# Will this change to a Trainium2 kernel pass its check?

The kernel runs 3 model parts in a row (unet, mamba780, pythia1b) on the 8 cores of one Trainium2 chip. It is written with Tile and Bass and kept as a source tree under src/, which a build step joins into one file. The check builds it, runs it in the instruction-level simulator with the race detector on, and compares the outputs with a reference. The source before the change passes.

## The change

~~~diff
--- a/src/mamba/output.py
+++ b/src/mamba/output.py
@@ -1,8 +1,10 @@
 from src.common.exchange import to_all
 from src.common.kernel import ALU, AXIS, BF
 from src.common.roots import by_act
+from src.common.stream import loaded
 from src.common.turn import columns, turn
 from src.mamba.config import EPS, INNER, LAST
+from src.mamba.plan import L_O
 def residual_rows(k, bank_a, bank_b):
     s, a = k.sb, k.act
     wide, fold, x = bank_a[:].bitcast(BF), bank_b[:].bitcast(BF), s["xrow"]
@@ -24,7 +26,7 @@
     a.copy(s["xres"][:].rearrange("p c t -> p (c t)"), turned).then_inc(k.sem("mo.x"), 1)
 def partial24(k, bank):
     s, pe, a, p = k.sb, k.pe, k.act, k.pool
-    pe.wait_ge(k.sem("w.mo"), 16 * 3)
+    pe.wait_ge(*loaded(k, L_O))
     pe.wait_ge(k.sem("mg.t"), 1)
     for m in range(3):
         for n in range(3):
--- a/src/mamba/plan.py
+++ b/src/mamba/plan.py
@@ -31,8 +31,8 @@
 PLAN += pack("UG", 12288, [("pb2", (P, CH), BF)])
 PLAN += pack("MA", 16992, [("rxs", (96, 3, 512), BF), ("vald3", (P, MINE), BF)])
 FIRST = UNET_LOADS
-L_U, L_UX, L_BC, L_BCX, L_Z, L_ZX, L_KP = range(FIRST, FIRST + 7)
-LOADS = FIRST + 7
+L_U, L_UX, L_BC, L_BCX, L_KP, L_Z, L_ZX, L_O = range(FIRST, FIRST + 8)
+LOADS = FIRST + 8
 def _rows(dst, src):
     by = src.rearrange("(r q) n -> r q n", q=160)
     return [(dst[:, 0:8], src.rearrange("(r q) n -> q r n", q=160)[0:128])] + [(dst[:, 8 + h], by[:, 128 + h : 160 : 2]) for h in range(2)]
@@ -45,13 +45,13 @@
     out = []
     for dst, src in ((wub[:, :, U:BC], mine), (wub[:, :, BC:WIDTH], w["u"][:, 3072:3328]), (k.sb["wz"], w["z"])):
         out += [_rows(dst, src[0:1280]), _extra(dst, src)]
-    return out
+    return out[:4], out[4:]
 def dt_loads(k):
     dst, src = k.sb["wdt"], k.ins["mamba780_w_dt"]
     return _rows(dst, src[0:1280]) + _extra(dst, src)
 def output_loads(k):
     by = k.ins["mamba780_w_o"].rearrange("(m p) n -> p m n", p=128)
-    return [(k.sb["wor"][:, m], by[:, m]) for m in range(3)]
+    return [[(k.sb["wor"][:, m], by[:, m]) for m in range(3)]]
 def vectors(k):
     s, ins = k.sb, {x: k.ins[f"mamba780_{x}"] for x in ("g_a", "taps", "dt_bias", "a_log", "skip", "g_o")}
     g, r = ins["g_a"], s["mvrow"]
--- a/src/pythia/plan.py
+++ b/src/pythia/plan.py
@@ -17,7 +17,7 @@
     ("upb", (P, UP, TOK), F32), ("hid", (P, UP, TOK), BF), ("eye8", (P, 128), BF)])
 PLAN += pack("MA", 0, [("rv", (P, 8, 2 * TOK), F32), ("po", (P, CHUNKS, TOK), F32), ("ysl", (P, 2, TOK), F32),
                           ("y2s", (TOK, HEAD), BF), ("smx", (TOK, 4), F32)])
-L_VP, L_UP0, L_UP1, L_DN0, L_PO, L_DN1 = range(MAMBA_LOADS, MAMBA_LOADS + 6)
+L_VP, L_UP0, L_UP1, L_PO, L_DN0, L_DN1 = range(MAMBA_LOADS, MAMBA_LOADS + 6)
 def _thirds(dst, src, cuts):
     return [(dst[:, a:b], src[:, a:b]) for a, b in zip(cuts, cuts[1:])]
 def _rows(x):
--- a/src/pythia/prep.py
+++ b/src/pythia/prep.py
@@ -27,12 +27,12 @@
     v.wait_ge(dv, 3)
     v.scalar_tensor_tensor(rot[:, 0:32], eye[0:64, 32:64], sin[0:64], rot[:, 0:32], ALU.mult, ALU.add).then_inc(dv, 1)
     v.scalar_tensor_tensor(rot[:, 32:64], eye[0:64, 0:32], sin[0:64], rot[:, 32:64], ALU.mult, ALU.add).then_inc(dv, 1)
-def keys(k, banks, spare):
+def keys(k, groups, banks, spare):
     s, pe, a, kp, ka = k.sb, k.pe, k.act, k.sem("pk.pe"), k.sem("pk.ac")
     pe.wait_ge(ring(k, L_KP), TURN * (L_KP // RING + 1))
-    for g in range(6):
+    for g in groups:
         m, b0, bank = g // 3, 8 * (g % 3), banks[g % 2][:].bitcast(BF)
-        if g >= 2:
+        if g - groups[0] >= 2:
             pe.wait_ge(ka, g - 1)
         for i in range(8):
             mm = pe.transpose(bank[:, 128 * i : 128 * i + 128], s["kp"][:, b0 + i, 128 * m : 128 * m + 128], s["eye_bf"][:])
--- a/src/schedule.py
+++ b/src/schedule.py
@@ -25,7 +25,6 @@
     conv.block1(k)
     load.late_dmas(k)
     after_gather(k, 0, k.act)
-    stream.issue_by(k.act, k.sem("w.mo"), mamba.output_loads(k))
     prep.dmas(k)
     warm(k, 27, k.ps[7])
     conv.convolve1(k)
@@ -42,29 +41,27 @@
     stream.issue_by(k.pool, k.sem("w.qkv"), pythia.attention(k, "q"))
     conv.block3(k)
     after_gather(k, 2, k.sp)
-    stream.issue(k, mamba.L_U, mamba.loads(k))
-    stream.issue(k, pythia.L_KP, pythia.early(k))
+    first, later = mamba.loads(k)
+    stream.issue(k, mamba.L_U, first + pythia.early(k) + later)
     after_gather(k, 2, k.pool)
     stream.issue_by(k.pool, k.sem("w.dt"), mamba.dt_loads(k))
-    stream.issue_by(k.pool, k.sem("w.qkv"), pythia.attention(k, "v"))
     prep.columns(k, k.ps[7])
     prep.diagonals(k)
     warm(k, 24, k.ps[5])
     attention.run(k, p_prep.dmas)
     conv.send(k, 3, "gB")
+    k.pe.wait_ge(k.sem("un.h"), 8)
+    p_prep.keys(k, range(0, 3), (k.ps[4], k.ps[5]), k.ps[7])
     prep.gains(k)
-    k.pe.wait_ge(k.sem("un.h"), 8)
-    warm(k, 14, k.ps[5])
+    warm(k, 3, k.ps[7])
     output.project(k)
     prep.late_gains(k)
     p_prep.columns(k, k.ps[5])
-    p_prep.keys(k, (k.ps[0], k.ps[1]), k.ps[7])
+    p_prep.keys(k, range(3, 6), (k.ps[0], k.ps[1]), k.ps[7])
 def mamba_stream(k, y0):
     after_gather(k, 4, k.sp)
-    stream.issue(k, pythia.L_VP, pythia.values(k) + pythia.up(k, 0) + pythia.up(k, 1))
+    stream.issue(k, mamba.L_O, mamba.output_loads(k) + pythia.values(k) + pythia.up(k, 0) + pythia.up(k, 1))
     output.own_rows(k, y0)
-    k.sp.wait_ge(k.sem("mj.pe"), 8)
-    stream.issue(k, pythia.L_DN0, pythia.down(k, 0))
 def mamba_layer(k, y0):
     b = k.ps
     k.pe.wait_ge(k.sem("pk.ac"), 6)
@@ -98,7 +95,7 @@
     k.pool.wait_ge(k.sem("mj.pe"), 6)
     rows.residual(k)
     output.send_rows(k, y0)
-    stream.issue_by(k.pool, k.sem("w.qkv"), pythia.attention(k, "k"))
+    stream.issue_by(k.pool, k.sem("w.qkv"), pythia.attention(k, "kv"))
     rows.repeat(k)
     k.pe.wait_ge(k.sem("mf.ac"), 16)
     ssd.link(k, b[7])
@@ -151,7 +148,7 @@
     b = k.ps
     k.sp.wait_ge(k.sem("mj.pe"), 11)
     k.sp.wait_ge(k.sem("mg.r24"), 64)
-    stream.issue(k, pythia.L_PO, pythia.out(k) + pythia.down(k, 1))
+    stream.issue(k, pythia.L_PO, pythia.out(k) + pythia.down(k, 0) + pythia.down(k, 1))
     k.pe.wait_ge(k.sem("mg.t"), 4)
     m_output.sum24(k, b[6])
     rows.partial_pe(k, 2, b[2], (k.sem("mo.x"), 4))
~~~

## Review

The diff splits the calls of keys in src/pythia/prep.py into two groups with banks k.ps[4], k.ps[5] first and the bank k.ps[7] as spare. What do the whole function keys and the functions near it read, write and wait for?

~~~text
$ cat -n src/pythia/prep.py | sed -n '1,75p'
1	from src.common.kernel import ACT, ALU, BF
2	from src.common.stream import RING, TURN, ring
3	from src.common.warm import warm
4	from src.pythia.config import CHUNKS, COS, NROWS, ROT, ROWS, SCALE, SIN, TOK
5	from src.pythia.plan import L_KP
6	NVEC = len(ROWS) + 4
7	def dmas(k):
8	    s, ld, ins = k.sb, k.sem("pp.ld"), k.ins
9	    at = 0
10	    for name, n in ROWS:
11	        k.act.dma_start(out=s["prow"][at : at + n, :], in_=ins[f"pythia1b_{name}"].rearrange("(k p) -> k p", p=128)).then_inc(ld, 16)
12	        at += n
13	    for row, name in ((COS, "cos"), (SIN, "sin")):
14	        for half in (0, ROT):
15	            k.act.dma_start(out=s["prow"][row : row + 1, half : half + ROT], in_=ins[f"pythia1b_{name}"]).then_inc(ld, 16)
16	def columns(k, bank):
17	    s, pe, v, dv = k.sb, k.pe, k.dve, k.sem("pp.dv")
18	    b, eye, rot = bank[:].bitcast(BF), s["eye"], s["rot"]
19	    pe.wait_ge(k.sem("pp.ld"), 16 * NVEC)
20	    pe.transpose(b[:, 0:NROWS], s["prow"][:], s["eye_bf"][0:NROWS, 0:NROWS]).then_inc(k.sem("pp.pe"), 1)
21	    v.wait_ge(k.sem("pp.pe"), 1)
22	    v.tensor_copy(s["pcol"][:], b[:, 0:NROWS]).then_inc(dv, 1)
23	    cos, sin = s["pcol"][:, COS : COS + 1], s["pcol"][:, SIN : SIN + 1]
24	    v.wait_ge(dv, 1)
25	    v.tensor_scalar(sin[32:64], sin[32:64], -1.0, None, ALU.mult).then_inc(dv, 1)
26	    v.tensor_scalar(rot[:], eye[0:64, 0:64], cos[0:64], None, ALU.mult).then_inc(dv, 1)
27	    v.wait_ge(dv, 3)
28	    v.scalar_tensor_tensor(rot[:, 0:32], eye[0:64, 32:64], sin[0:64], rot[:, 0:32], ALU.mult, ALU.add).then_inc(dv, 1)
29	    v.scalar_tensor_tensor(rot[:, 32:64], eye[0:64, 0:32], sin[0:64], rot[:, 32:64], ALU.mult, ALU.add).then_inc(dv, 1)
30	def keys(k, banks, spare):
31	    s, pe, a, kp, ka = k.sb, k.pe, k.act, k.sem("pk.pe"), k.sem("pk.ac")
32	    pe.wait_ge(ring(k, L_KP), TURN * (L_KP // RING + 1))
33	    for g in range(6):
34	        m, b0, bank = g // 3, 8 * (g % 3), banks[g % 2][:].bitcast(BF)
35	        if g >= 2:
36	            pe.wait_ge(ka, g - 1)
37	        for i in range(8):
38	            mm = pe.transpose(bank[:, 128 * i : 128 * i + 128], s["kp"][:, b0 + i, 128 * m : 128 * m + 128], s["eye_bf"][:])
39	        mm.then_inc(kp, 1)
40	        warm(k, 3, spare)
41	        a.wait_ge(kp, g + 1)
42	        a.activation(s["kT"][:, m, b0 : b0 + 8].rearrange("p b s -> p (b s)"), bank, ACT.Copy, scale=SCALE).then_inc(ka, 1)
43	def gains(k):
44	    for i in range(4):
45	        src = k.sb["pcol"][:, CHUNKS * i : CHUNKS * i + CHUNKS].unsqueeze(2).to_broadcast([128, CHUNKS, TOK])
46	        k.dve.tensor_copy(k.sb["pgain"][:, i], src).then_inc(k.sem("pg.dv"), 1)
~~~

keys uses no clear: group g waits for pk.ac at g-1 when g minus the first is 2 or more, writes one of two banks and spare, and ACT writes kT. The first three groups now run before output.project. What stands before and after on PE, ACT, SP and Pool in src/schedule.py, which the diff edits?

~~~text
$ cat -n src/schedule.py | sed -n '1,80p'
1	from concourse import mybir
2	from src.common import arena, stream
3	from src.common.exchange import GAIN, PIECES, arrival, on_rank0_wait, sends_done
4	from src.common.kernel import BF
5	from src.common.warm import warm
6	from src.common.tables import EXP, GELU, SILU, SQRT, load_table
7	from src.mamba import conv as m_conv, decay, gate, norm, output as m_output, plan as mamba, prep, proj, rows, ssd
8	from src.pythia import attention as p_attention, ffn, norm as p_norm, output as p_output, plan as pythia, prep as p_prep, qkv as p_qkv
9	from src.unet import attention, conv, load, output, plan as unet
10	from src.unet.config import TAPS
11	def after_sends(k, n, *engs):
12	    for eng in engs:
13	        eng.wait_ge(k.sem(f"agl{n}"), PIECES)
14	def after_gather(k, n, *engs):
15	    for eng in engs:
16	        eng.wait_ge(arrival(k, n, "B"), 16 * (n // 2 + 1))
17	def unet_layer(k):
18	    load.dmas(k)
19	    stream.issue(k, unet.L_C1, unet.taps(k, 1, TAPS[:2]))
20	    q, key = unet.query_key(k, "q"), unet.query_key(k, "k")
21	    load.turn(k)
22	    prep.columns_begin(k)
23	    rows.squares_begin(k)
24	    prep.masks(k)
25	    conv.block1(k)
26	    load.late_dmas(k)
27	    after_gather(k, 0, k.act)
28	    stream.issue_by(k.act, k.sem("w.mo"), mamba.output_loads(k))
29	    prep.dmas(k)
30	    warm(k, 27, k.ps[7])
31	    conv.convolve1(k)
32	    after_gather(k, 0, k.sp)
33	    stream.issue(k, unet.L_C2, unet.taps(k, 2, TAPS) + q[:1])
34	    conv.block2(k)
35	    after_sends(k, 1, k.sp, k.act)
36	    stream.issue(k, unet.L_K, key[:1] + q[1:] + key[1:])
37	    stream.issue_by(k.act, k.sem("w.v"), unet.value(k))
38	    stream.issue_by(k.act, k.sem("w.o"), unet.out(k))
39	    warm(k, 25, k.ps[0])
40	    conv.convolve2(k)
41	    after_sends(k, 1, k.pool)
42	    stream.issue_by(k.pool, k.sem("w.qkv"), pythia.attention(k, "q"))
43	    conv.block3(k)
44	    after_gather(k, 2, k.sp)
45	    stream.issue(k, mamba.L_U, mamba.loads(k))
46	    stream.issue(k, pythia.L_KP, pythia.early(k))
47	    after_gather(k, 2, k.pool)
48	    stream.issue_by(k.pool, k.sem("w.dt"), mamba.dt_loads(k))
49	    stream.issue_by(k.pool, k.sem("w.qkv"), pythia.attention(k, "v"))
50	    prep.columns(k, k.ps[7])
51	    prep.diagonals(k)
52	    warm(k, 24, k.ps[5])
53	    attention.run(k, p_prep.dmas)
54	    conv.send(k, 3, "gB")
55	    prep.gains(k)
56	    k.pe.wait_ge(k.sem("un.h"), 8)
57	    warm(k, 14, k.ps[5])
58	    output.project(k)
59	    prep.late_gains(k)
60	    p_prep.columns(k, k.ps[5])
61	    p_prep.keys(k, (k.ps[0], k.ps[1]), k.ps[7])
62	def mamba_stream(k, y0):
63	    after_gather(k, 4, k.sp)
64	    stream.issue(k, pythia.L_VP, pythia.values(k) + pythia.up(k, 0) + pythia.up(k, 1))
65	    output.own_rows(k, y0)
66	    k.sp.wait_ge(k.sem("mj.pe"), 8)
67	    stream.issue(k, pythia.L_DN0, pythia.down(k, 0))
68	def mamba_layer(k, y0):
69	    b = k.ps
70	    k.pe.wait_ge(k.sem("pk.ac"), 6)
71	    norm.squares(k)
72	    output.turn_rows(k, b[5])
73	    def aside(k):
74	        proj.dt(k, b[0])
75	        norm.sums(k, b[7])
76	    proj.first(k, (b[3], b[1], b[2]), aside)
77	    decay.steps(k, b[0])
78	    norm.spread(k, b[6])
79	    decay.cumulate(k, b[0])
80	    decay.fades(k, 0, b[7], "mn.dv", 1)
~~~

schedule.py shows k.ps[5] reused at line 60 by p_prep.columns after the new early keys write k.ps[5] (group 1) and k.ps[4] (groups 0, 2); in columns PE waits for pp.ld alone. Hazards: that reuse, banks of output.project at line 58, attention's banks, kT and kp memory, L_ renumbering. Which banks and ACT waits does output.project have?

~~~text
$ cat -n src/unet/output.py | sed -n '1,75p'
1	from src.common.exchange import gather160, to_rank0
2	from src.common.kernel import ALU, BF
3	from src.common.project import folded, pieces
4	from src.common.turn import columns, turn
5	from src.unet.config import BO, CUT, MINE
6	def project(k):
7	    v, s, o, y, g, w, vec = k.dve, k.sb, k.sem("un.o"), k.sem("un.y"), k.sb["gB"], k.sb["wo"], k.sb["vec"]
8	    k.pe.wait_ge(k.sem("w.o"), 16 * 3)
9	    pieces(k, 3, 32, CUT, 512, [(k.ps[2], lambda ch: w[:, ch, 0:128], lambda ch, a, b: g[:, ch, a:b], o)])
10	    folded(k, k.ps[3], lambda ch: w[:, ch, 128:160], lambda ch, j: g[:, ch, 128 * j : 128 * j + 128], o)
11	    v.wait_ge(o, 1)
12	    v.scalar_tensor_tensor(s["x0"][:], k.ps[2][:], vec[:, BO, 0:1], s["xn0"][:], ALU.add, ALU.add).then_inc(y, 1)
13	    v.wait_ge(o, 2)
14	    v.scalar_tensor_tensor(s["x1"][:], k.ps[3][:, 0:128], vec[:, BO, 1:2], s["xn1"][:], ALU.add, ALU.add).then_inc(y, 1)
15	    gather160(k, 4, s["yT"], s["x0"][:, 0:384], s["x1"], CUT, y, 2)
16	def turn_rows(k, bank):
17	    pe, v, s, o, y = k.pe, k.dve, k.sb, k.sem("un.o"), k.sem("un.y")
18	    bank = bank[:].bitcast(BF)
19	    pe.wait_ge(y, 2)
20	    turn(k, zip(columns(bank, 5), [*columns(s["x0"][:], 4), s["x1"][:]])).then_inc(o, 1)
21	    v.wait_ge(o, 3)
22	    v.tensor_copy(s["xt"][:, :, 0:128], bank[:, 0:512].rearrange("p (i c) -> p i c", i=4)).then_inc(y, 1)
23	    v.tensor_copy(s["xt"][:, :, 128:160], bank[:, 512:640].rearrange("p (j c) -> p j c", j=4)).then_inc(y, 1)
24	def rows_view(dram):
25	    return dram.rearrange("(i p) c -> p i c", p=128)
26	def own_rows(k, dram):
27	    k.sp.wait_ge(k.sem("un.y"), 4)
28	    k.sp.dma_start(out=rows_view(dram)[:, :, 0:MINE], in_=k.sb["xt"][:]).then_inc(k.sem("un.own"), 16)
29	def send_rows(k, dram):
30	    k.pool.wait_ge(k.sem("un.y"), 4)
31	    to_rank0(k, lambda r: [(rows_view(dram)[:, :, MINE * r : MINE * r + MINE], k.sb["xt"][:])], "un.rows")
~~~

output.project uses k.ps[2] and k.ps[3] and in these lines makes PE wait for w.o alone; DVE reads the results, ACT is absent. It hands the PE work to pieces and folded of src/common/project.py, imported at line 3. Do they make PE wait for ACT or touch k.ps[5] or k.ps[4] before columns rewrites k.ps[5]?

~~~text
$ cat -n src/common/project.py | sed -n '1,60p'
1	from src.common.exchange import arrival
2	ALL = range(10)
3	def pieces(k, n, value, cut, width, products, aside=None):
4	    def part(product, chunks, a, b, first, last):
5	        bank, lhs, rhs, done = product
6	        for ch in chunks:
7	            mm = k.pe.matmul(bank[:, a:b], lhs(ch), rhs(ch, a, b), start=(first and ch == 0), stop=(last and ch == 7), skip_group_check=True)
8	        if last and done is not None:
9	            mm.then_inc(done, 1)
10	    k.pe.wait_ge(arrival(k, n, "A"), value)
11	    for i, p in enumerate(products):
12	        if aside and aside[0] == i:
13	            aside[1](k)
14	        part(p, range(8), 0, cut, True, False)
15	    k.pe.wait_ge(arrival(k, n, "F"), 2 * value)
16	    for p in products:
17	        part(p, (8, 9), 0, width, False, False)
18	    k.pe.wait_ge(arrival(k, n, "B"), value)
19	    for p in products:
20	        part(p, range(8), cut, width, False, True)
21	def whole(k, bank, lhs, rhs, done):
22	    for ch in ALL:
23	        mm = k.pe.matmul(bank, lhs(ch), rhs(ch), start=(ch == 0), stop=(ch == 9))
24	    mm.then_inc(done, 1)
25	def folded(k, bank, lhs, rhs, done):
26	    for ch in ALL:
27	        for j in range(4):
28	            mm = k.pe.matmul(bank[32 * j : 32 * j + 32, 0:128], lhs(ch), rhs(ch, j), start=(ch == 0), stop=(ch == 9), tile_position=(0, 32 * j))
29	    mm.then_inc(done, 1)
~~~

Before the columns transpose at src/pythia/prep.py line 20, PE must learn that ACT finished reading k.ps[5] for group 1, which is pk.ac at 2. Which lines of src/ wait for or increase pk.ac, pk.pe, pp.ld, pp.pe, and who else waits for un.h?

~~~text
$ grep -rnE '"pk\.|"pp\.|"un\.h"|def late_gains|def warm|def gains|"mo\.x"|"w\.mo"|\(rank' src
src/mamba/output.py:15:        a.copy(by[:, :, 128 + h : 160 : 2], fold[0:LAST, 128 * h : 128 * h + 128].rearrange("p (r c) -> p r c", r=8)).then_inc(k.sem("mo.x"), 1)
src/mamba/output.py:16:    a.wait_ge(k.sem("mo.x"), 2)
src/mamba/output.py:17:    a.copy(x[:, 1280:1536], x[:, 0:256]).then_inc(k.sem("mo.x"), 1)
src/mamba/output.py:21:    pe.wait_ge(k.sem("mo.x"), 3)
src/mamba/output.py:24:    a.copy(s["xres"][:].rearrange("p c t -> p (c t)"), turned).then_inc(k.sem("mo.x"), 1)
src/mamba/output.py:27:    pe.wait_ge(k.sem("w.mo"), 16 * 3)
src/mamba/output.py:64:    v.wait_ge(k.sem("mo.x"), 4)
src/mamba/prep.py:68:def gains(k):
src/mamba/prep.py:77:def late_gains(k):
src/pythia/attention.py:10:    pe.wait_ge(k.sem("pk.ac"), 6)
src/pythia/prep.py:8:    s, ld, ins = k.sb, k.sem("pp.ld"), k.ins
src/pythia/prep.py:17:    s, pe, v, dv = k.sb, k.pe, k.dve, k.sem("pp.dv")
src/pythia/prep.py:19:    pe.wait_ge(k.sem("pp.ld"), 16 * NVEC)
src/pythia/prep.py:20:    pe.transpose(b[:, 0:NROWS], s["prow"][:], s["eye_bf"][0:NROWS, 0:NROWS]).then_inc(k.sem("pp.pe"), 1)
src/pythia/prep.py:21:    v.wait_ge(k.sem("pp.pe"), 1)
src/pythia/prep.py:31:    s, pe, a, kp, ka = k.sb, k.pe, k.act, k.sem("pk.pe"), k.sem("pk.ac")
src/pythia/prep.py:43:def gains(k):
src/schedule.py:28:    stream.issue_by(k.act, k.sem("w.mo"), mamba.output_loads(k))
src/schedule.py:56:    k.pe.wait_ge(k.sem("un.h"), 8)
src/schedule.py:70:    k.pe.wait_ge(k.sem("pk.ac"), 6)
src/schedule.py:141:    rows.spread(k, 2, b[1], (k.sem("mo.x"), 3))
src/schedule.py:157:    rows.partial_pe(k, 2, b[2], (k.sem("mo.x"), 4))
src/common/warm.py:1:def warm(k, n, bank):
src/common/exchange.py:22:def engines(rank):
src/common/exchange.py:23:    mask = get_cc_xor_peer_info(rank, rank).peer_dma_mask
src/unet/conv.py:34:    s, a, h = k.sb, k.act, k.sem("un.h")
src/unet/conv.py:42:    gather160(k, n, k.sb[buf], k.sb["h0"][:], k.sb["h1"], CUT, k.sem("un.h"), 2 * n + 2)
src/unet/conv.py:73:    v.wait_ge(k.sem("un.h"), 2)
src/unet/attention.py:106:    v.tensor_tensor(s[h][:], mixed, s[rec][:], ALU.mult).then_inc(k.sem("un.h"), 1)
~~~

pieces makes PE wait for arrivals of exchange 3 and folded has no wait; neither file names ACT. pk.ac is waited only in keys, at schedule line 70 and src/pythia/attention.py line 10. What do gains and late_gains of src/mamba/prep.py, run between keys and columns, make PE or ACT wait for?

~~~text
$ cat -n src/mamba/prep.py | sed -n '25,90p'
25	    k.pool.affine_select(m, m, pattern=[[0, 4], [1, 128]], compare_op=ALU.is_ge, fill=MASK, base=0, channel_multiplier=-1).then_inc(k.sem("mp.pool"), 1)
26	def columns(k, bank):
27	    s, pe, v, tp, dv = k.sb, k.pe, k.dve, k.sem("mp.pe"), k.sem("mp.dv")
28	    b = bank[:].bitcast(BF)
29	    pe.wait_ge(k.sem("mp.ld"), 16 * (NVEC + 2))
30	    turn(k, [(b[:, 0:17], s["mvrow"][:]), *zip(turned(b[:, 32:52], 5, 4), turned(s["trow"][:], 5))])
31	    pe.matmul(bank[:, 64:82], s["ones_bf"][0:1, :], s["brow3"][:]).then_inc(tp, 1)
32	    v.memset(s["wcol"][:], 1.0)
33	    v.wait_ge(tp, 1)
34	    v.wait_ge(k.sem("mp.pool"), 2)
35	    v.tensor_copy(s["mask4"][:], s["mask_f"][:]).then_inc(dv, 1)
36	    v.tensor_copy(s["gcol"][:], b[:, 0:17]).then_inc(dv, 1)
37	    v.tensor_copy(s["tapc"][:], b[:, 32:52]).then_inc(dv, 1)
38	    v.tensor_copy(s["b18"][:], bank[:, 64:82]).then_inc(dv, 1)
39	    v.wait_ge(dv, 5)
40	    v.tensor_copy(s["skc"][0:64, :], s["b18"][0:64, 12:18:2])
41	    v.tensor_copy(s["skc"][64:128, :], s["b18"][64:128, 13:18:2]).then_inc(dv, 1)
42	    v.wait_ge(dv, 6)
43	    v.memset(s["wcol"][:, 0:1], 2.0)
44	    v.memset(s["wcol"][0:96, 1:2], 2.0)
45	    v.memset(s["wcol"][0:16, 8:10], 2.0)
46	    v.tensor_copy(s["tri_bf"][:], s["tri"][:])
47	    v.tensor_copy(s["pick"][:], s["pickx"][:]).then_inc(dv, 1)
48	def diagonals(k):
49	    s, v = k.sb, k.dve
50	    v.wait_ge(k.sem("mp.dv"), 7)
51	    for i in range(20):
52	        v.tensor_scalar(s["dg"][:, i], s["eye_bf"][:], s["tapc"][:, i : i + 1], None, ALU.mult)
53	    for m in range(3):
54	        mm = v.tensor_scalar(s["dskip"][:, m], s["eye_bf"][:], s["skc"][:, m : m + 1], None, ALU.mult)
55	    mm.then_inc(k.sem("mp.dv"), 1)
56	def scaled(k, eng, name, chunks):
57	    w, done = k.sb[name], k.sem("mp.w" if eng is k.dve else "mp.wa")
58	    for ch in chunks:
59	        col = k.sb["gcol"][:, ch : ch + 1]
60	        if eng is k.dve:
61	            eng.tensor_scalar(w[:, ch], w[:, ch], col, None, ALU.mult).then_inc(done, 1)
62	        else:
63	            eng.activation(w[:, ch], w[:, ch], ACT.Identity, scale=col).then_inc(done, 1)
64	def repeated(k, name):
65	    w = k.sb[name]
66	    for ch, x, rows in FOLD:
67	        k.dve.scalar_tensor_tensor(w[0:rows, ch], w[0:rows, x], k.sb["gcol"][0:rows, x : x + 1], w[0:rows, ch], ALU.mult, ALU.add).then_inc(k.sem("mp.w"), 1)
68	def gains(k):
69	    for eng, loads in ((k.dve, (L_U, L_UX, L_BC, L_BCX)), (k.act, (L_Z, L_ZX))):
70	        for i in loads:
71	            eng.wait_ge(*loaded(k, i))
72	    k.act.wait_ge(k.sem("mp.dv"), 3)
73	    scaled(k, k.dve, "wub", range(10))
74	    scaled(k, k.act, "wz", range(10))
75	    k.dve.wait_ge(k.sem("mp.w"), 10)
76	    repeated(k, "wub")
77	def late_gains(k):
78	    v, w = k.dve, k.sb["wdt"][:, 0:10]
79	    v.wait_ge(k.sem("w.dt"), 16 * 6)
80	    v.tensor_tensor(w, w, k.sb["gcol"][:, 0:10].unsqueeze(2).to_broadcast([128, 10, 6]), ALU.mult).then_inc(k.sem("mp.w"), 1)
81	    v.wait_ge(k.sem("mp.w"), 15)
82	    repeated(k, "wdt")
83	    v.wait_ge(k.sem("mp.wa"), 10)
84	    repeated(k, "wz")
~~~

The arrival waits of pieces could carry an order with ACT only if a send of exchange 3 stands behind ACT's key copies. Who sends and who increments the arrivals A, F and B in src/common/exchange.py, which project.py imports?

~~~text
$ cat -n src/common/exchange.py | sed -n '1,80p'
1	from concourse.replica_groups import get_cc_xor_peer_info
2	from src.common.kernel import CORES
3	PIECES = 64
4	def to_all(k, dst, src, pattern, arrived, local, **sizes):
5	    return k.pool.remote_dma_broadcast_einops(dst, src, remote_sem=arrived, local_sem=local, repeat=pattern, sizes=sizes or None)
6	def deal(k, dst, src, pattern, arrived, local):
7	    return k.pool.remote_dma_broadcast_einops(dst, src, remote_sem=arrived, local_sem=local, rearrange=pattern)
8	def arrival(k, n, piece):
9	    return k.sem(f"ag{n % 2}{piece}")
10	def gather160(k, n, buf, wide, fold, cut, sem, value):
11	    width = wide.shape[1]
12	    js = width // 128
13	    local = k.sem(f"agl{n}")
14	    def straight(piece, a, b):
15	        to_all(k, buf[:, 0:8, a:b], wide[:, a:b], "R p t -> S p R t", arrival(k, n, piece), local)
16	    k.pool.wait_ge(sem, value - 1)
17	    straight("A", 0, cut)
18	    k.pool.wait_ge(sem, value)
19	    for h in range(2):
20	        to_all(k, buf[:, 8 + h, 0:width], fold[h : 32 * js : 2, :], "R (j c) t -> S (R c) (j t)", arrival(k, n, "F"), local, j=js)
21	    straight("B", cut, width)
22	def engines(rank):
23	    mask = get_cc_xor_peer_info(rank, rank).peer_dma_mask
24	    return [e for e in range(16) if mask >> e & 1]
25	GAIN = sum(len(engines(r)) for r in range(1, CORES))
26	def to_rank0(k, moves, sem):
27	    for arm in k.pool.switch_core_id(n=128):
28	        r = arm.logical % CORES
29	        if r == 0:
30	            k.pool.nop()
31	            continue
32	        peer = get_cc_xor_peer_info(arm.logical, r)
33	        assert peer.peer_dma_mask == sum(1 << e for e in engines(r))
34	        todo = moves(r)
35	        for i, (dst, src) in enumerate(todo):
36	            mask = sum(1 << e for e in engines(r)[i :: len(todo)])
37	            k.pool.remote_dma(dst, src, k.sem(sem), k.sem("p2p"), peer.peer_pid, peer.peer_routing_id, mask)
38	def on_rank0_wait(k, sem, value, ready):
39	    for arm in k.pool.switch_core_id(n=128):
40	        if arm.logical % CORES == 0:
41	            k.pool.wait_ge(k.sem(sem), value)
42	        else:
43	            k.pool.nop()
44	    k.pool.nop().then_inc(k.sem(ready), 1)
45	def sends_done(k, calls):
46	    for arm in k.pool.switch_core_id(n=128):
47	        r = arm.logical % CORES
48	        if r:
49	            k.pool.wait_ge(k.sem("p2p"), calls * len(engines(r)))
50	        else:
51	            k.pool.nop()
~~~

Which banks and ACT reads does src/unet/attention.py have?

~~~text
$ cat -n src/unet/attention.py | sed -n '45,124p'
45	    if rt == 0:
46	        pe.wait_ge(ex, 1)
47	        pe.wait_ge(k.sem("un.qa"), 2)
48	        pe.wait_ge(k.sem("un.qd"), 2)
49	    elif rt == 1:
50	        pe.wait_ge(k.sem("un.qd"), 3)
51	    else:
52	        pe.wait_ge(ex, 2 * rt - 1)
53	    r = slice(128 * rt, 128 * rt + 128)
54	    for i, b in enumerate(TURNED[rt % 2]):
55	        mm = scores_t(k, k.ps[b], slice(0, 512), 64 * i, s["k0"][:, r], s["q0"][:], s["mrow"][:])
56	    mm.then_inc(k.sem("un.st"), 1)
57	    if rt == 3:
58	        a.wait_ge(k.sem("un.st"), 5)
59	        a.copy(s["mrowc"][:], k.ps[6][:, 0:256]).then_inc(ex, 1)
60	    a.wait_ge(k.sem("un.st"), 2 + rt if rt < 3 else 6)
61	    for i, b in enumerate(TURNED[rt % 2]):
62	        a.activation(s["pt"][:, i, rt], k.ps[b][:], ACT.Exp).then_inc(ex, 1)
63	def shared(k, pair):
64	    pe, a, s, ex = k.pe, k.act, k.sb, k.sem("un.ex")
65	    pe.wait_ge(ex, 8 if pair == 0 else 10)
66	    for rt in range(2):
67	        for half in range(2):
68	            r = slice(256 * pair + 128 * rt, 256 * pair + 128 * rt + 128)
69	            bank, cols = k.ps[TURNED[pair][half]], slice(256 * rt, 256 * rt + 256)
70	            mm = scores_t(k, bank, cols, 64 * half, s["ks"][:, r], s["qs"][:], s["mrowc"][:])
71	    mm.then_inc(k.sem("un.st"), 1)
72	    a.wait_ge(k.sem("un.st"), 7 + pair)
73	    for half in range(2):
74	        src = k.ps[TURNED[pair][half]][:].rearrange("p (r t) -> p r t", r=2)
75	        a.activation(s["ptc"][:, 2 * pair : 2 * pair + 2, 256 * half : 256 * half + 256], src, ACT.Exp).then_inc(ex, 1)
76	def mix_own(k, rt):
77	    k.pe.wait_ge(k.sem("un.ex"), 2 * rt + 3 if rt < 3 else 10)
78	    if rt == 0:
79	        k.pe.wait_ge(k.sem("un.mx"), 12)
80	    for bank in (0, 1):
81	        for head in range(2):
82	            val = k.sb["ones_bf"][:, 0:64] if bank else k.sb["v0"][:, rt, 64 * head : 64 * head + 64]
83	            mm = k.pe.matmul(k.ps[bank][64 * head : 64 * head + 64, :], val, k.sb["pt"][:, head, rt], start=(rt == 0), stop=(rt == 3),
84	                             tile_position=(0, 64 * head))
85	    if rt == 3:
86	        mm.then_inc(k.sem("un.st"), 1)
87	def mix_shared(k):
88	    k.pe.wait_ge(k.sem("un.ex"), 14)
89	    for rt in range(4):
90	        for bank, val in ((6, k.sb["v0"][:, rt, 128:160]), (7, k.sb["ones_bf"][:, 0:32])):
91	            for j in range(4):
92	                mm = k.pe.matmul(k.ps[bank][32 * j : 32 * j + 32, 0:128], val, k.sb["ptc"][:, rt, 128 * j : 128 * j + 128],
93	                                 start=(rt == 0), stop=(rt == 3), tile_position=(0, 32 * j))
94	    mm.then_inc(k.sem("un.st"), 1)
95	def normalize(k, i):
96	    a, v, s = k.act, k.dve, k.sb
97	    rec, mixed, sums, h = (("rec0", k.ps[0][:], k.ps[1][:], "h0"), ("rec1", k.ps[6][:, 0:128], k.ps[7][:, 0:128], "h1"))[i]
98	    ln = k.sem("un.ln")
99	    a.wait_ge(k.sem("un.st"), 9 + i)
100	    a.activation(s[rec][:], sums, ACT.Ln).then_inc(ln, 1)
101	    a.wait_ge(ln, 1 + 2 * i)
102	    a.activation(s[rec][:], s[rec][:], ACT.Exp, scale=-1.0).then_inc(ln, 1)
103	    v.wait_ge(ln, 2 + 2 * i)
104	    if i == 0:
105	        v.wait_ge(k.sem("agl2"), PIECES)
106	    v.tensor_tensor(s[h][:], mixed, s[rec][:], ALU.mult).then_inc(k.sem("un.h"), 1)
107	def run(k, act_gap):
108	    load_table(k, EXP_LN)
109	    qkv.query_key(k)
110	    qkv.shared_query(k)
111	    qkv.evacuate(k, act_gap)
112	    score(k, 0)
113	    score(k, 1)
114	    qkv.shared_key(k)
115	    score(k, 2)
116	    qkv.value(k, (0, 1))
117	    score(k, 3)
118	    qkv.value(k, (2, 3))
119	    for t in range(4):
120	        maximum(k, t)
121	    qkv.evacuate_value(k)
122	    score(k, 4)
123	    minus_max(k, k.ps[0], ((0, 0, range(4)), (64, 1, range(4))), 8)
124	    k.act.wait_ge(k.sem("un.st"), 1)
~~~

The diff adds L_O, gives L_KP, L_Z, L_ZX and L_DN0 other numbers, and calls loaded with L_O; keys calls ring with L_KP. How does src/common/stream.py turn a load number into a semaphore, a count and a wait?

~~~text
$ cat -n src/common/stream.py | sed -n '1,60p'
1	RING = 8
2	TURN = 48
3	def ring(k, i):
4	    return k.sem(f"w{i % RING}")
5	def loaded(k, i):
6	    return ring(k, i), TURN * (i // RING + 1)
7	def issue(k, first, loads):
8	    for i, parts in enumerate(loads, first):
9	        assert len(parts) == 3
10	        if i >= RING:
11	            k.sp.wait_ge(ring(k, i), TURN * (i // RING))
12	        for dst, src in parts:
13	            k.sp.dma_start(out=dst, in_=src).then_inc(ring(k, i), 16)
14	def issue_by(eng, sem, parts):
15	    for dst, src in parts:
16	        eng.dma_start(out=dst, in_=src).then_inc(sem, 16)
~~~

Exchange 3 is sent by Pool on un.h, the ring waits count 48 per turn, gains makes only DVE and ACT wait, late_gains only DVE: no PE wait for group 1 was found. Open: memory and loads. What do src/pythia/plan.py's placements of kT and kp, attention with kv, and early give?

~~~text
$ cat -n src/pythia/plan.py | sed -n '1,75p'
1	from src.common.arena import pack
2	from src.common.kernel import BF, F32, P
3	from src.mamba.plan import L_KP, LOADS as MAMBA_LOADS
4	from src.pythia.config import CHUNKS, HEAD, NROWS, OWN, TOK, UP
5	PLAN = pack("PK", 0, [("kT", (P, 2, TOK, 128), BF), ("pwq", (P, CHUNKS, HEAD), BF), ("pwk", (P, CHUNKS, HEAD), BF), ("pwv", (P, CHUNKS, HEAD), BF),
6	                      ("vp", (P, TOK, HEAD), BF)])
7	PLAN += pack("MA", 0, [("kp", (P, TOK, HEAD), BF)])
8	PLAN += pack("UW", 0, [("wup", (P, CHUNKS, 128 * UP), BF)])
9	PLAN += [("wdown", (P, UP, 2048), BF, "MW", 0), ("pwo", (P, 2, 2048), BF, "MW", 32768)]
10	PLAN += pack("SPARE", 3584, [("prow", (NROWS, 128), BF), ("pcol", (P, NROWS), F32), ("rot", (64, 64), BF)])
11	PLAN += pack("UA", 1280, [("y2row", (TOK, 2048), BF)])
12	PLAN += pack("UA", 6400, [
13	    ("xT", (P, CHUNKS, TOK), BF), ("ha", (P, CHUNKS, TOK), BF), ("hm", (P, CHUNKS, TOK), BF), ("pgain", (P, 4, CHUNKS, TOK), BF), ("pt1", (P, CHUNKS, TOK), BF),
14	    ("xf", (P, OWN, TOK), F32), ("xsq", (P, OWN, TOK), BF), ("xh", (P, OWN, TOK), BF), ("rsb", (P, TOK), F32), ("lnm", (P, TOK), F32), ("lnr", (P, TOK), F32),
15	    ("dgs", (TOK, TOK), F32), ("qk", (P, 2, 2, TOK), BF), ("vT", (P, 2, TOK), F32), ("prod", (P, 2, TOK), F32), ("sS", (P, TOK), F32),
16	    ("pe1", (TOK, 130), BF), ("pT", (P, TOK), BF), ("dg2", (TOK, 2, TOK), F32), ("rp", (P, 2, TOK), F32), ("mixT", (P, 2, TOK), BF),
17	    ("upb", (P, UP, TOK), F32), ("hid", (P, UP, TOK), BF), ("eye8", (P, 128), BF)])
18	PLAN += pack("MA", 0, [("rv", (P, 8, 2 * TOK), F32), ("po", (P, CHUNKS, TOK), F32), ("ysl", (P, 2, TOK), F32),
19	                          ("y2s", (TOK, HEAD), BF), ("smx", (TOK, 4), F32)])
20	L_VP, L_UP0, L_UP1, L_DN0, L_PO, L_DN1 = range(MAMBA_LOADS, MAMBA_LOADS + 6)
21	def _thirds(dst, src, cuts):
22	    return [(dst[:, a:b], src[:, a:b]) for a, b in zip(cuts, cuts[1:])]
23	def _rows(x):
24	    return x.rearrange("(k p) n -> p k n", p=128)
25	def early(k):
26	    past = k.ins["pythia1b_k_past"].rearrange("b o s e -> s (b o) e")
27	    return [_thirds(k.sb["kp"], past, (0, 8, 16, 24))]
28	def attention(k, names):
29	    return [(k.sb[f"pw{x}"][:], _rows(k.ins[f"pythia1b_w_{x}"])) for x in names]
30	def values(k):
31	    return [_thirds(k.sb["vp"], k.ins["pythia1b_v_past"].rearrange("b o s e -> s (b o) e"), (0, 8, 16, 24))]
32	def up(k, half):
33	    cuts = (0, 3, 6, 8) if half == 0 else (8, 11, 14, 16)
34	    return [_thirds(k.sb["wup"], _rows(k.ins["pythia1b_w_up"]), cuts)]
35	def down(k, half):
36	    cuts = (0, 2, 3, 4) if half == 0 else (4, 6, 7, 8)
37	    return [_thirds(k.sb["wdown"], _rows(k.ins["pythia1b_w_down"]), cuts)]
38	def out(k):
39	    o, w = _rows(k.ins["pythia1b_w_o"]), k.sb["pwo"]
40	    return [[(w[:, 0], o[:, 0]), (w[:, 1, 0:1024], o[:, 1, 0:1024]), (w[:, 1, 1024:2048], o[:, 1, 1024:2048])]]
~~~

src/mamba/plan.py defines L_O, MAMBA_LOADS' base and the placements of wor and wz that the diff now loads in another order. Who shares their bytes there?

~~~text
$ cat -n src/mamba/plan.py | sed -n '1,60p'
1	from concourse import bass
2	from src.common.arena import pack
3	from src.common.kernel import BF, F32, P
4	from src.mamba.config import BC, CH, CHUNKS, EXTRA, HEADS, LAST, MINE, ROWS, U, WIDTH
5	from src.unet.plan import LOADS as UNET_LOADS
6	KC = CHUNKS + EXTRA
7	PLAN = pack("CONST", 4096, [("tri", (P, 128), F32), ("ones_f", (P, 128), F32), ("mask4", (P, 512), BF), ("mask_f", (P, 512), F32)])
8	PLAN += pack("MW", 0, [("wub", (P, KC, WIDTH), BF), ("wz", (P, KC, MINE), BF), ("wdt", (P, KC, HEADS), BF)])
9	PLAN += pack("CONST", 1632, [("tri_bf", (P, 128), BF), ("dah", (P, 18), BF), ("dal", (P, 18), BF), ("gT24", (P, 3, 32), BF)])
10	PLAN += pack("MO", 0, [("wor", (P, 3, CH), BF)])
11	PLAN += pack("UG", 0, [("rx", (ROWS, 3, CH), BF), ("r24", (96, 2, CH), BF), ("link", (P, 384), BF), ("put2", (P, 2, 128), BF), ("pb", (P, 2, CH), BF),
12	                       ("ssg24", (LAST, 8), F32), ("ssr", (96, 8, 3), F32)])
13	PLAN += pack("UG", 9216, [("yb", (P, 3, 512), BF)])
14	PLAN += pack("UG", 15360, [("p24", (96, 512), BF)])
15	PLAN += pack("MA", 7680, [("rb", (P, 3, CH), BF)])
16	PLAN += pack("UA", 6400, [
17	    ("E", (P, 18, 128), BF), ("vald", (P, 3, MINE), BF), ("vald2", (P, 2, MINE), BF), ("S1", (P, MINE), BF), ("S2", (P, MINE), BF),
18	    ("ysum", (P, 2, MINE), F32)])
19	PLAN += pack("UA", 19456, [("wcol", (P, 10), BF), ("pick", (P, 80), BF)])
20	PLAN += pack("UA", 2560, [("xrow", (LAST, CH), BF), ("xres", (P, 12, LAST), BF)])
21	PLAN += pack("MA", 0, [("sq", (P, CHUNKS, 384), BF)])
22	PLAN += pack("MA", 0, [("sz", (P, 3, MINE), BF), ("mg", (P, 3, MINE), BF), ("gT", (P, 3, 384), BF), ("sqj", (P, MINE), BF)])
23	PLAN += pack("MA", 7680, [("Rb", (P, 384), F32), ("uS", (P, 5, 392), BF), ("valT", (P, 3, 384), BF), ("putT", (P, 384), BF), ("getT", (P, 384), BF)])
24	PLAN += pack("MA", 16992, [
25	    ("dg", (P, 20, 128), BF), ("dskip", (P, 3, 128), BF), ("mvrow", (17, 128), BF), ("trow", (4, 640), BF), ("brow3", (1, 18), BF),
26	    ("gcol", (P, 17), F32), ("tapc", (P, 20), F32), ("b18", (P, 18), F32), ("skc", (P, 3), F32), ("rst", (P, 3), F32),
27	    ("dx", (P, 18), F32), ("dl", (P, 18), F32), ("dt", (P, 18), F32), ("da", (P, 18), F32), ("na", (P, 6), F32), ("nrl", (P, 18), F32),
28	    ("tot", (P, 18), F32), ("er", (P, 18), F32), ("de", (P, 18), F32), ("et", (P, 18), F32), ("ssq", (P, 3), F32),
29	    ("rs", (96, 3), F32), ("rs24", (24, 1), F32), ("pickx", (P, 80), F32),
30	    ("f2", (P, 12), F32), ("f3", (P, 6), F32)])
31	PLAN += pack("UG", 12288, [("pb2", (P, CH), BF)])
32	PLAN += pack("MA", 16992, [("rxs", (96, 3, 512), BF), ("vald3", (P, MINE), BF)])
33	FIRST = UNET_LOADS
34	L_U, L_UX, L_BC, L_BCX, L_Z, L_ZX, L_KP = range(FIRST, FIRST + 7)
35	LOADS = FIRST + 7
36	def _rows(dst, src):
37	    by = src.rearrange("(r q) n -> r q n", q=160)
38	    return [(dst[:, 0:8], src.rearrange("(r q) n -> q r n", q=160)[0:128])] + [(dst[:, 8 + h], by[:, 128 + h : 160 : 2]) for h in range(2)]
39	def _extra(dst, src):
40	    last = src[1408:1440].rearrange("(c h) n -> c h n", h=2)
41	    return [(dst[:, 10], src[1280:1408]), (dst[0:96, 11], src[1440:1536]), (dst[0:16, 12:14], last)]
42	def loads(k):
43	    wub, w = k.sb["wub"], {x: k.ins[f"mamba780_w_{x}"] for x in "zu"}
44	    mine = w["u"][:, bass.ds(k.rank(k.sp) * MINE, MINE)]
45	    out = []
46	    for dst, src in ((wub[:, :, U:BC], mine), (wub[:, :, BC:WIDTH], w["u"][:, 3072:3328]), (k.sb["wz"], w["z"])):
47	        out += [_rows(dst, src[0:1280]), _extra(dst, src)]
48	    return out
49	def dt_loads(k):
50	    dst, src = k.sb["wdt"], k.ins["mamba780_w_dt"]
51	    return _rows(dst, src[0:1280]) + _extra(dst, src)
52	def output_loads(k):
53	    by = k.ins["mamba780_w_o"].rearrange("(m p) n -> p m n", p=128)
54	    return [(k.sb["wor"][:, m], by[:, m]) for m in range(3)]
55	def vectors(k):
56	    s, ins = k.sb, {x: k.ins[f"mamba780_{x}"] for x in ("g_a", "taps", "dt_bias", "a_log", "skip", "g_o")}
57	    g, r = ins["g_a"], s["mvrow"]
58	    by = g[0:1280].rearrange("(r q) -> r q", q=160)
59	    out = [(r[0:8, :], by[:, 0:128], False)]
60	    out += [(r[8 + h : 9 + h, :].rearrange("o (r c) -> o r c", r=8), by[:, 128 + h : 160 : 2].unsqueeze(0), True) for h in range(2)]
~~~

The reuse of k.ps[5] is a PE write against an ACT read, so its outcome depends on how the simulator's race detector judges. Which lines in docs say how a race is defined?

~~~text
$ grep -rnE '[Rr]ace.?(detect|condition|cond)|vector.?clock|happens.before' docs
(library or docs, not printed)
~~~

docs/trainium-docs/memories/02-psum.md line 206 says that the race detector raises a bank conflict when two engines' accesses to one bank and quadrant are unordered. PE's columns transpose and ACT's group 1 copy in k.ps[5] are such a pair on the lines read; memory of wor, kT and the tail of the ring order stay open. Does the check report that race?

## Verdict

1. The change runs key groups 0 to 2 before output.project, in k.ps[4] and k.ps[5]; group 1 uses k.ps[5] (prep.py 34), which ACT copies to kT (line 42), raising pk.ac to 2.
2. p_prep.columns (schedule.py 60) then transposes on PE into k.ps[5]. Before, all keys came after columns and used k.ps[0] and k.ps[1], so ACT read no key from k.ps[5].
3. PE now waits for pk.ac at 1 for group 2, and the next pk.ac wait is at 4, for group 5, after columns. Between them, up to columns, PE waits for w.o (output.py 8), arrivals of exchange 3 (project.py 10, 15, 18), sent by Pool on un.h, and pp.ld, whose DMAs go to attention.run at schedule.py 53. gains and late_gains make only DVE and ACT wait. None of these follows ACT's copy.
4. The copy of group 1 is therefore unordered with the transpose: same bank, two engines. The time spent in project likely hides it in data, but the detector judges order. This risk weighs most and likely fires.
5. Group counts hold: groups 3 and 4 take k.ps[1] and k.ps[0], group 5 waits for 4. schedule.py 70 waits for 6 before mamba reuses banks.
6. The ring is consistent with loaded (stream.py 5-13): six mamba loads split at four, then L_KP, L_Z, L_ZX, each of three parts.
7. Open: earlier tenants of MO and PK, the readers of the MW bytes under down 0, and the w.qkv waits; those lines were not read.

Forecast: data race.

## The check

~~~text
tile_stack_unet_mamba780_pythia1b.py: 39 modules, 1894 lines
E   concourse.bass_interp.WorkerRaceCondition: Worker process crashed during simulation: 1 (exit code 1), 2 (exit code 1), 3 (exit code 1), 4 (exit code 1), 5 (exit code 1), 6 (exit code 1), 7 (exit code 1)
E   Worker 1 raised bass_rust.PsumBankConflict: PSUM bank conflict (core 0): PE WRITE(bank5) and the earlier Activation READ(bank5) both use PSUM bank 5, partitions 0-31, and nothing orders them: the earlier instruction is Activation instruction #91 and engine PE is only synchronized with Activation instructions through #90. Two engines may not access one 2048-byte PSUM bank within the same 32-partition quadrant at the same time, reads included and whether or not their bytes overlap (here partitions 0-127 on Activation and 0-127 on PE): the bank is one single-ported RAM per partition and the hardware does not arbitrate. On trn2 the NEFF runs to completion and NRT reports TRAINIUM_NC_ERROR_TYPE_PSUM_COLLISION (NRT_EXEC_COMPLETED_WITH_ERR, code 1004), a colliding read can return corrupted data and a colliding Activation or DVE write is mostly dropped; measured for every pairing of a PE write, an Activation read or write and a DVE read or write in one block, clean across quadrants and across banks. Order the two with a semaphore wait, or put them on different banks. (neuron-cc's schedul
E   Prior Instruction I-1481 : ACT Activation wait:S[pk_pe]>=2 out=[dt.bfloat16@timed_kernel/kT_216_set+1024:[[6144, 128], [1, 1024]]] in=[dt.bfloat16@bank5_set:[[1024, 128], [1, 1024]], 0, 0.0625, 0] func=ActivationFunctionType.Copy  update:S[pk_ac]++1 layer=timed_kernel
E   Current Instruction I-1616 :  PE Matmult wait:S[pp_ld]>=224 out=[dt.bfloat16@bank5_set:[[1024, 128], [1, 84]]] in=[dt.bfloat16@timed_kernel/eye_bf_97_set:[[128, 84], [1, 84]], dt.bfloat16@timed_kernel/prow_225_set:[[128, 84], [1, 128]]] start_tensor_calc=True stop_tensor_calc=True is_transpose=True tile_size=(128, 128) tile_position=(0, 0)  update:S[pp_pe]++1 layer=timed_kernel
E   Prior READ AP: PhysicalAccessPattern(ap=[[1024, 128], [1, 1024]], offset=0, dtype=dt.bfloat16, dynamic_ap_info=None, memref='bank5', memsetref='bank5_set', shape_register=None, bass_ap=None)
E   Current WRITE AP: PhysicalAccessPattern(ap=[[1024, 128], [1, 84]], offset=0, dtype=dt.bfloat16, dynamic_ap_info=None, memref='bank5', memsetref='bank5_set', shape_register=None, bass_ap=None)
E   Prior Instruction Traceback:
E     File "test_sim_stack_unet_mamba780_pythia1b.py", line 1161, in test_tile_stack_unet_mamba780_pythia1b
E       _rtest()
E     File "test_sim_stack_unet_mamba780_pythia1b.py", line 867, in test_tile_stack_unet_mamba780_pythia1b
E       _ret = tile_stack_unet_mamba780_pythia1b_kernel(tc, ins, outs)
E     File "src/main.py:9, in tile_stack_unet_mamba780_pythia1b_kernel
E       schedule__run(common_kernel__Kernel(tc, ins, outs))
E     File "src/schedule.py:223, in schedule__run
E       schedule__unet_layer(k)
E     File "src/schedule.py:54, in schedule__unet_layer
E       pythia_prep__keys(k, range(0, 3), (k.ps[4], k.ps[5]), k.ps[7])
E     File "src/pythia/prep.py:42, in pythia_prep__keys
E       a.activation(s["kT"][:, m, b0 : b0 + 8].rearrange("p b s -> p (b s)"), bank, common_kernel__ACT.Copy, scale=pythia_config__SCALE).then_inc(ka, 1)
E   Current Instruction Traceback:
E     File "test_sim_stack_unet_mamba780_pythia1b.py", line 1161, in test_tile_stack_unet_mamba780_pythia1b
E       _rtest()
E     File "test_sim_stack_unet_mamba780_pythia1b.py", line 867, in test_tile_stack_unet_mamba780_pythia1b
E       _ret = tile_stack_unet_mamba780_pythia1b_kernel(tc, ins, outs)
E     File "src/main.py:9, in tile_stack_unet_mamba780_pythia1b_kernel
E       schedule__run(common_kernel__Kernel(tc, ins, outs))
E     File "src/schedule.py:223, in schedule__run
E       schedule__unet_layer(k)
E     File "src/schedule.py:59, in schedule__unet_layer
E       pythia_prep__columns(k, k.ps[5])
E     File "src/pythia/prep.py:20, in pythia_prep__columns
E       pe.transpose(b[:, 0:pythia_config__NROWS], s["prow"][:], s["eye_bf"][0:pythia_config__NROWS, 0:pythia_config__NROWS]).then_inc(k.sem("pp.pe"), 1)
E   (The other workers' errors are in this exception's `raised`, and on stderr.)
1 failed
~~~

## Finding the cause

The output answers the question with yes: PE's write of bank5 in columns is unordered with ACT instruction 91, the copy of group 1. PE stands synchronized only through 90. Does a PE wait for pk.ac at 2 ahead of columns cure it, and does the run then reach the places left open?

PsumBankConflict on bank5: the transpose of p_prep.columns (src/pythia/prep.py line 20, called at src/schedule.py line 59) writes it while ACT's copy of key group 1 (prep.py line 42, called at schedule.py line 54) may still read it. PE writes group 1 to k.ps[5]; ACT waits for pk.pe at 2, copies it to kT and raises pk.ac to 2. PE's last wait for pk.ac before columns is that of group 2, for 1, which covers ACT only through group 0's copy. Then come output.project and the wait for pp.ld at 224, neither of which follows group 1's copy. The change moved groups 0 to 2 ahead of columns with banks k.ps[4] and k.ps[5], while columns kept k.ps[5] without a wait for pk.ac.

~~~diff
--- a/src/schedule.py
+++ b/src/schedule.py
@@ -56,6 +56,7 @@
     warm(k, 3, k.ps[7])
     output.project(k)
     prep.late_gains(k)
+    k.pe.wait_ge(k.sem("pk.ac"), 2)
     p_prep.columns(k, k.ps[5])
     p_prep.keys(k, range(3, 6), (k.ps[0], k.ps[1]), k.ps[7])
 def mamba_stream(k, y0):
~~~

The conflict on bank5 should go, since pk.ac reaches 2 only with group 1's copy, and ACT has no wait ahead of that copy which depends on columns. The early keys stay in place. The check likely passes; the memory of wor and kT and the w.qkv waits were not read and could still fail.

~~~text
tile_stack_unet_mamba780_pythia1b.py: 39 modules, 1895 lines
Relative error of output 0 in the simulator: 2.766e-03
Relative error of output 1 in the simulator: 4.553e-03
Relative error of output 2 in the simulator: 5.439e-03
1 passed
~~~

## Why

The change calls keys in src/pythia/prep.py for groups 0 to 2 before output.project. ACT copies group 1 from k.ps[5] to kT and raises pk.ac to 2. p_prep.columns then makes PE transpose into k.ps[5], while PE's last wait for pk.ac was for 1, which covers group 0's copy but not group 1's. The first run raised PsumBankConflict on bank5, with PE synchronized through Activation instruction 90 and the copy being 91. With one added line, a PE wait for pk.ac at 2 before columns, the check passed.

In these runs the transpose into k.ps[5] failed where nothing ordered it after ACT's copy of a key group from that bank, and held where PE waited for that copy or, as before the change, no key group used k.ps[5].

Read before the verdict: src/pythia/prep.py:1-75, src/schedule.py:1-80, src/unet/output.py:1-75, src/common/project.py:1-60, src/mamba/prep.py:25-90, src/common/exchange.py:1-80, src/unet/attention.py:45-124, src/common/stream.py:1-60, src/pythia/plan.py:1-75, src/mamba/plan.py:1-60.
